# Will this change to a Trainium2 kernel pass its check?

The kernel runs 3 model parts in a row (swinl, fnetl, tinyllama) on the 8 cores of one Trainium2 chip. It is written with Tile and Bass and kept as a source tree under src/, which a build step joins into one file. The check builds it, runs it in the instruction-level simulator with the race detector on, and compares the outputs with a reference. The source before the change passes.

## The change

~~~diff
--- a/src/common/consts.py
+++ b/src/common/consts.py
@@ -6,6 +6,8 @@
     ("eighth", "x2", 16128, [128, 128], BF16),
     ("flip", "const", 768, [128, 32], BF16),
     ("ones", "const", 832, [1, 128], BF16),
+    ("pr_src", "const", 7520, [128, 2], F32),
+    ("pr_dst", "out", 9216, [128, 16], F32),
     ("neg_half", "const", 1088, [128, 2], F32),
     ("tiny", "const", 1120, [128, 8], F32),
     ("mean8", "const", 6656, [128, 128], F32),
@@ -20,6 +22,7 @@
     g, t, pool = k.nc.gpsimd, k.t, k.pool
     k.at["tiny"] = pool.mark(g.memset(t["tiny"][:], 0.0))
     g.memset(t["neg_half"][:], -0.5)
+    k.at["pr_src"] = pool.mark(g.memset(t["pr_src"][:], 0.0))
     k.at["ones"] = pool.mark(g.memset(t["ones"][:], 1.0))
     pool.then(g.memset(t["ident"][:], 0.0))
     k.at["ident"] = pool.mark(diagonal(k, t["ident"][:], -1, 0))
--- a/src/common/exchange.py
+++ b/src/common/exchange.py
@@ -10,4 +10,8 @@
         k.at[name] = got, i.ins.remote_sem_inc()
         k.at[name + "_sent"] = sent, k.nc.gpsimd.remote_dma_broadcast_local_sem_inc
         k.sent.append(k.at[name + "_sent"])
+    def probe(self, i, *marks):
+        k = self.k
+        self.send(f"probe{i}", k.t["pr_dst"][:, 2 * i : 2 * i + 2], k.t["pr_src"][:16, :], k.at["pr_src"], *marks, repeat="R b f -> S (R b) f")
+        k.pool.wait(k.at[f"probe{i}_sent"])
 
--- a/src/common/kernel.py
+++ b/src/common/kernel.py
@@ -28,6 +28,8 @@
     def close(self, done, early):
         for sem, n in self.sent:
             self.pool.wait((sem, n))
+        for i in range(8):
+            self.pool.wait(self.at[f"probe{i}"])
         self.pool.mark(self.nc.gpsimd.memset(self.t["tiny"][:, 2:3], 0.0))
         early = dict(early)
         for name in list(early):
--- a/src/common/stream.py
+++ b/src/common/stream.py
@@ -32,6 +32,7 @@
             k.sp.wait((self.ring[i], 16 * turn))
         k.nc.sync.dma_start(out=dst, in_=src).then_inc(self.ring[i], 16)
         self.begun.append((self.ring[i], 16 * (turn + 1)))
+        self.last = (self.ring[i], 16 * (turn + 1))
         if name:
             k.at[name], self.begun = self.begun, []
         return name
--- a/src/schedule.py
+++ b/src/schedule.py
@@ -62,6 +62,7 @@
     nc.gpsimd.remote_dma_hostgen_rebase()
     ln_in.transposed(k)
     consts.windows(k)
+    k.exchange.probe(0, k.at["w_v"])
     k.rank_pool = nc.gpsimd.partition_id()
 def second_loads(k):
     swinl_loads.block(k, k.rank_pool, k.at["s2"])
@@ -72,7 +73,9 @@
     k.exchange.send("x_got", k.t["x_got"][:], k.t["x_own"][:], k.at["x_own"], rearrange="R (S b) f -> S (R b) f")
     nc.scalar.preload_act_table(ACT.Gelu_apprx_tanh)
     fnetl_loads.channels(k, "sin_d", k.pool_side, k.rank_pool)
+    k.exchange.probe(1, k.at["sin_t"])
     k.stream.pieces(3, k.at["mix_got2_sent"], k.at["x_got_sent"])
+    w3 = k.stream.last
     consts.one_hot(k, 7)
     tables.spread(k, 2)
     consts.mean8(k, 3)
@@ -92,6 +95,7 @@
     ln_mid.transposed(k)
     ln_mid.send(k, "h2c")
     ln_mid.to_channels(k)
+    k.exchange.probe(2, w3)
     tables.transpose(k, (4, 5, 6))
     warm(k, 10, 7, hot(k, "w_v"))
     ln_mid.send(k, "h2de", k.at["h2cg"])
@@ -99,7 +103,9 @@
     k.pe.wait(k.at["w_up1"])
     warm(k, 8, 7, hot(k))
     mlp.up(k, "c", (4, 5, 6))
+    w2 = k.stream.last
     mlp.down_channels(k, (0, 1, 7))
+    k.exchange.probe(3, w2)
     fourier.begin(k)
     mlp.up(k, "d", (4, 5, 6))
     warm(k, 2, 0, hot(k))
@@ -123,9 +129,12 @@
     tokens.add(k, "yf", 2, 3, 6)
     tokens.first(k, 2, 3, 6, tokens.nothing, tokens.nothing, lambda: mlp.down(k, "d", 0, 0, 3, k.act))
     k.stream.pieces(3, k.at["yf2"])
+    w3 = k.stream.last
     tokens.send_transposed(k, "xT2", "x1hi", "xT2", 2, 3, 7, k.dve)
+    k.exchange.probe(4, w3)
     tokens.low_part(k, 2)
     k.stream.pieces(6, k.at["xT2_sent"])
+    w6 = k.stream.last
     tokens.begin_first(k, 0, 2, 2)
     gate_up.fold(k, 0)
     mlp.up(k, "e", (4, 5, 0))
@@ -134,6 +143,7 @@
     fnetl_mlp.down(k, 2, 2, 4, both)
     fnetl_mlp.send(k, 2)
     tokens.send_transposed(k, "xT01", "x1hi", "xT01", 0, 2, 7, k.dve)
+    k.exchange.probe(5, w6)
     mlp.down(k, "d", 0, 1, 3, k.act)
     for j, (batch, i) in enumerate((("d", 1), ("d", 2), ("e", 0), ("e", 1))):
         for n in range(2):
@@ -161,7 +171,9 @@
             fnetl_mlp.down_half(k, a, 0, n, (6, 2)[a] + n)
         fnetl_mlp.send(k, a, k.at["z"])
     mlp.finish(k, 6, k.at["y0c0"], k.at["y0c1"])
+    k.exchange.probe(6, k.at["w_up7"])
     mlp.send_rows(k)
+    k.exchange.probe(7, k.at["w_dn3_5"])
     gate_up.fold(k, 5, 6, 7)
     gate_up.matmuls(k, range(4))
     inputs.rows(k, 3)
~~~

## Review

The diff adds tiles pr_src at const offset 7520 and pr_dst at out offset 9216, eight probe sends and eight waits in close. This look opens src/common/consts.py, which the diff edits: in what form are tiles declared, and which neighbours in const lie near 7520?

~~~text
$ cat -n src/common/consts.py | sed -n '1,60p'
1	from src.common.types import ACT, BF16, F32, OP
2	PLAN = [
3	    ("ident", "const", 0, [128, 128], BF16),
4	    ("wsel", "const", 256, [128, 256], BF16),
5	    ("wsel12", "x2", 16384, [96, 180], BF16),
6	    ("eighth", "x2", 16128, [128, 128], BF16),
7	    ("flip", "const", 768, [128, 32], BF16),
8	    ("ones", "const", 832, [1, 128], BF16),
9	    ("neg_half", "const", 1088, [128, 2], F32),
10	    ("tiny", "const", 1120, [128, 8], F32),
11	    ("mean8", "const", 6656, [128, 128], F32),
12	    ("dev8", "const", 5600, [128, 128], F32),
13	    ("mod16", "x2", 16896, [16, 128], BF16),
14	    ("mod12", "x2", 17152, [12, 96], BF16),
15	    ("blk8", "x2", 17408, [8, 128], BF16),
16	]
17	def diagonal(k, out, step, base, value=1.0):
18	    return k.nc.gpsimd.affine_select(out=out, in_=out, pattern=[[step, out.shape[1]]], compare_op=OP.not_equal, fill=value, base=base, channel_multiplier=1)
19	def first(k):
20	    g, t, pool = k.nc.gpsimd, k.t, k.pool
21	    k.at["tiny"] = pool.mark(g.memset(t["tiny"][:], 0.0))
22	    g.memset(t["neg_half"][:], -0.5)
23	    k.at["ones"] = pool.mark(g.memset(t["ones"][:], 1.0))
24	    pool.then(g.memset(t["ident"][:], 0.0))
25	    k.at["ident"] = pool.mark(diagonal(k, t["ident"][:], -1, 0))
26	def reversal(k):
27	    g, t, pool = k.nc.gpsimd, k.t, k.pool
28	    pool.then(g.memset(t["flip"][:], 0.0))
29	    for i in range(4):
30	        k.at["flip"] = pool.then(diagonal(k, t["flip"][:], 1, -32 * i - 31))
31	def windows(k):
32	    g, t, pool = k.nc.gpsimd, k.t, k.pool
33	    g.memset(t["wsel"][:], 0.0)
34	    k.at["zeros"] = pool.then(g.memset(t["wsel12"][:], 0.0))
35	    for name, n in (("mod16", 16), ("mod12", 12)):
36	        out = t[name][:].rearrange("p (h b) -> p h b", b=n)
37	        k.at[name] = pool.mark(g.tensor_copy(out, t["ident"][:n, :n].unsqueeze(1).to_broadcast([n, 8, n])))
38	    out = t["blk8"][:].rearrange("p (h b) -> p h b", b=16)
39	    k.at["blk8"] = pool.mark(g.tensor_copy(out, t["ident"][:8, :8].unsqueeze(2).to_broadcast([8, 8, 16])))
40	def one_hot(k, bank):
41	    nc, t = k.nc, k.t
42	    k.take(bank)
43	    k.pe.wait(k.at["blk8"])
44	    out = k.arena.bank(bank, dtype=BF16)
45	    nc.tensor.transpose(out[:, :16], t["mod16"][:], t["ident"][:16, :16])
46	    m = k.pe.mark(nc.tensor.transpose(out[:96, 16:28], t["mod12"][:], t["ident"][:12, :12]))
47	    k.dve.wait(m, k.at["zeros"])
48	    nc.vector.tensor_copy(t["wsel"][:, 128:144], out[:, :16])
49	    k.at["consts"] = k.dve.mark(nc.vector.tensor_copy(t["wsel12"][:, 84:96], out[:96, 16:28]))
50	    k.give([k.at["consts"]], bank)
51	def mean8(k, bank):
52	    k.take(bank)
53	    k.pe.wait(k.at["mod16"])
54	    out = k.arena.bank(bank)[:, :128]
55	    k.act.wait(k.pe.mark(k.nc.tensor.matmul(out, lhsT=k.t["mod16"][:], rhs=k.t["mod16"][:], start=True, stop=True)))
56	    m = k.act.mark(k.nc.scalar.activation(k.t["mean8"][:], out, ACT.Identity, scale=0.125))
57	    k.give([m], bank)
58	    k.at["eighth"] = k.act.mark(k.nc.scalar.activation(k.t["eighth"][:], k.t["ident"][:], ACT.Identity, scale=0.125))
59	    k.dve.wait(m)
60	    k.at["mean8"] = k.dve.mark(k.nc.vector.tensor_tensor(out=k.t["dev8"][:], in0=k.t["ident"][:], in1=k.t["mean8"][:], op=OP.subtract))
~~~

Tiles are declared as name, region, byte offset, shape, type; in src/common/consts.py mean8 at 6656 spans 512 bytes per partition, to 7168, below 7520. Other neighbours are in other plans. This look follows the "const" and "out" regions of the two added rows: which declarations and region bases in src use them?

~~~text
$ grep -rnE '"(const|out)",|"const"|"out"' src
src/swinl/plan.py:11:    ("colb", "const", 1152, [128, 48], BF16),
src/swinl/plan.py:12:    ("rows", "const", 1248, [6, 128], BF16),
src/swinl/plan.py:13:    ("cols", "const", 1504, [128, 60], F32),
src/swinl/plan.py:14:    ("b_o", "const", 1760, [1, 768], BF16),
src/swinl/plan.py:15:    ("b_dn1", "const", 3296, [1, 768], BF16),
src/swinl/plan.py:16:    ("st1", "const", 4832, [128, 2, 12], F32),
src/swinl/plan.py:17:    ("mv1", "const", 4928, [128, 2, 4], F32),
src/swinl/plan.py:18:    ("mx", "const", 4960, [128, 6, 4], F32),
src/swinl/plan.py:19:    ("rs", "const", 5056, [128, 3, 8], F32),
src/swinl/plan.py:20:    ("st2", "const", 5152, [128, 12], F32),
src/swinl/plan.py:21:    ("mv2", "const", 5216, [128, 4], F32),
src/common/arena.py:3:    "const": 7680,
src/common/arena.py:10:    "out": 13312,
src/common/consts.py:3:    ("ident", "const", 0, [128, 128], BF16),
src/common/consts.py:4:    ("wsel", "const", 256, [128, 256], BF16),
src/common/consts.py:7:    ("flip", "const", 768, [128, 32], BF16),
src/common/consts.py:8:    ("ones", "const", 832, [1, 128], BF16),
src/common/consts.py:9:    ("neg_half", "const", 1088, [128, 2], F32),
src/common/consts.py:10:    ("tiny", "const", 1120, [128, 8], F32),
src/common/consts.py:11:    ("mean8", "const", 6656, [128, 128], F32),
src/common/consts.py:12:    ("dev8", "const", 5600, [128, 128], F32),
src/tinyllama/plan.py:6:    ("g_rows", "const", 7168, [16, 128], BF16),
src/tinyllama/plan.py:7:    ("g_col", "const", 7424, [128, 16], F32),
src/tinyllama/plan.py:8:    ("ms", "const", 7488, [128, 8], F32),
src/fnetl/plan.py:11:    ("b_up2b", "const", 5280, [128, 4], BF16),
src/fnetl/plan.py:12:    ("b_up2", "const", 5312, [128, 4], F32),
src/fnetl/plan.py:30:    ("z_rows", "out", 7168, [128, 1024], BF16),
~~~

The declarations showed ms at const 7488 with 8 F32 values, ending at 7520, and const of size 7680, so pr_src at 7520 to 7528 fits there. z_rows starts at out 7168 and its 2048 bytes end at 9216. The result points to src/common/arena.py for region sizes: how are regions laid out, and can other names cover out from 9216?

~~~text
$ cat -n src/common/arena.py | sed -n '1,60p'
1	from src.common.types import F32
2	ZONES = {
3	    "const": 7680,
4	    "w_in": 24576,
5	    "w_o": 9216,
6	    "w_mlp1": 9216,
7	    "w_dft": 32768,
8	    "w_mlp2": 16384,
9	    "w_l3": 69632,
10	    "out": 13312,
11	    "x2": 27488,
12	}
13	class Arena:
14	    def __init__(self, nc):
15	        self.nc, at, self.base = nc, 0, {}
16	        total = sum(ZONES.values())
17	        self.slab = nc.alloc_sbuf_tensor("arena_slab", [128, total // 4], F32)
18	        start = nc.sbuf_base - total
19	        for zone, size in ZONES.items():
20	            self.base[zone] = start + at
21	            at += size
22	        self.psum = nc.alloc_psum_tensor("arena_psum", [128, 8 * 512], F32)
23	        self.span = {}
24	    def put(self, name, zone, offset, shape, dtype):
25	        size = 4 if dtype == F32 else 2
26	        for n in shape[1:]:
27	            size *= n
28	        assert offset % 32 == 0 and offset + size <= ZONES[zone], (name, offset, size)
29	        t = self.nc.alloc_sbuf_tensor_at(name, list(shape), dtype, offset=self.base[zone] + offset)
30	        self.span[name] = self.base[zone] + offset, self.base[zone] + offset + size
31	        return t
32	    def aliases(self, name):
33	        lo, hi = self.span[name]
34	        return [n for n, (a, b) in self.span.items() if n != name and a < hi and lo < b]
35	    def bank(self, b, n=1, dtype=F32):
36	        ap = self.psum[:, b * 512 : (b + n) * 512]
37	        return ap if dtype == F32 else ap.bitcast(dtype)
~~~

The same grep result listed src/tinyllama/plan.py with g_rows, g_col and ms in const. This look reads that plan whole: does it place further tiles in the out region or near const 7520 in a form the pattern did not match?

~~~text
$ cat -n src/tinyllama/plan.py | sed -n '1,60p'
1	from src.common.types import BF16, F32
2	DRAM = [("y2g", [96, 2048], BF16, True)]
3	PLAN = [
4	    ("w_gu", "w_l3", 0, [128, 2, 16, 704], BF16),
5	    ("w_dn3", "w_l3", 45056, [128, 6, 2048], BF16),
6	    ("g_rows", "const", 7168, [16, 128], BF16),
7	    ("g_col", "const", 7424, [128, 16], F32),
8	    ("ms", "const", 7488, [128, 8], F32),
9	    ("rms_own", "w_dft", 32320, [128, 2], F32),
10	    ("rms", "w_dft", 32352, [128, 2], F32),
11	    ("square", "w_dft", 32384, [128, 128], BF16),
12	    ("zT", "w_dft", 17408, [128, 8, 128], BF16),
13	    ("th", "w_dft", 4096, [128, 704], F32),
14	    ("hid3", "w_dft", 6912, [128, 704], BF16),
15	    ("hidT3", "w_in", 4608, [128, 6, 128], BF16),
16	    ("part3", "x2", 23392, [128, 2048], BF16),
17	    ("y2", "w_in", 21248, [96, 256], BF16),
18	    ("gated", "w_dft", 8704, [128, 704], F32),
19	    ("red3", "x2", 17760, [96, 2048], BF16),
20	]
~~~

src/tinyllama/plan.py places nothing in out; the arena gives out 13312 bytes, and put asserts an offset in multiples of 32 and the zone size, neither of which rejects an alias. The earlier pattern could miss zones named another way. From arena.put and aliases: who calls these, or addresses memory by zone or offset outside the plans?

~~~text
$ grep -rnE '\.put\(|aliases\(|\.base\[|\.base\b|\.span|alloc_sbuf|ZONES|\.slab|zone' src
src/schedule.py:22:        k.put(plan)
src/common/arena.py:2:ZONES = {
src/common/arena.py:15:        self.nc, at, self.base = nc, 0, {}
src/common/arena.py:16:        total = sum(ZONES.values())
src/common/arena.py:17:        self.slab = nc.alloc_sbuf_tensor("arena_slab", [128, total // 4], F32)
src/common/arena.py:19:        for zone, size in ZONES.items():
src/common/arena.py:20:            self.base[zone] = start + at
src/common/arena.py:23:        self.span = {}
src/common/arena.py:24:    def put(self, name, zone, offset, shape, dtype):
src/common/arena.py:28:        assert offset % 32 == 0 and offset + size <= ZONES[zone], (name, offset, size)
src/common/arena.py:29:        t = self.nc.alloc_sbuf_tensor_at(name, list(shape), dtype, offset=self.base[zone] + offset)
src/common/arena.py:30:        self.span[name] = self.base[zone] + offset, self.base[zone] + offset + size
src/common/arena.py:32:    def aliases(self, name):
src/common/arena.py:33:        lo, hi = self.span[name]
src/common/arena.py:34:        return [n for n, (a, b) in self.span.items() if n != name and a < hi and lo < b]
src/common/kernel.py:17:        for name, zone, offset, shape, dtype in plan:
src/common/kernel.py:18:            self.t[name] = self.arena.put(name, zone, offset, shape, dtype)
src/common/kernel.py:34:            for other in self.arena.aliases(name) if name in self.t else ():
~~~

In the diff, probe is defined in src/common/exchange.py and send gets tile arguments, marks and repeat: how does send allocate its semaphores?

~~~text
$ cat -n src/common/exchange.py | sed -n '1,30p'
1	class Exchange:
2	    def __init__(self, k):
3	        self.k, self.n = k, 0
4	    def send(self, name, dst, src, *after, **form):
5	        k, tc = self.k, self.k.tc
6	        got, sent = tc.alloc_semaphore(f"got_{self.n}", fresh=True), tc.alloc_semaphore(f"sent_{self.n}")
7	        self.n += 1
8	        k.pool.wait(*after)
9	        i = k.nc.gpsimd.remote_dma_broadcast_einops(dst, src, remote_sem=got, local_sem=sent, **form)
10	        k.at[name] = got, i.ins.remote_sem_inc()
11	        k.at[name + "_sent"] = sent, k.nc.gpsimd.remote_dma_broadcast_local_sem_inc
12	        k.sent.append(k.at[name + "_sent"])
~~~

The close hunk of the diff lies in src/common/kernel.py and adds eight waits on remote probe counts. This look reads that file: what is k.sent, and what follows the waits in close?

~~~text
$ cat -n src/common/kernel.py | sed -n '1,75p'
1	from src.common.arena import Arena
2	from src.common.exchange import Exchange
3	from src.common.lanes import Lane
4	from src.common.stream import Side, Stream
5	class Kernel:
6	    def __init__(self, tc, ins):
7	        self.tc, self.nc, self.ins = tc, tc.nc, ins
8	        nc = tc.nc
9	        self.pe, self.act, self.dve = Lane(tc, nc.tensor, "pe"), Lane(tc, nc.scalar, "act"), Lane(tc, nc.vector, "dve")
10	        self.pool, self.sp = Lane(tc, nc.gpsimd, "pool"), Lane(tc, nc.sync, "sp")
11	        self.arena = Arena(nc)
12	        self.t, self.dram, self.at, self.sent = {}, {}, {}, []
13	        self.bank_free = {b: () for b in range(8)}
14	        self.stream, self.exchange = Stream(self), Exchange(self)
15	        self.act_side, self.pool_side, self.sp_side = Side(self, self.act, "aside"), Side(self, self.pool, "pside"), Side(self, self.sp, "sside")
16	    def put(self, plan):
17	        for name, zone, offset, shape, dtype in plan:
18	            self.t[name] = self.arena.put(name, zone, offset, shape, dtype)
19	    def put_dram(self, plan):
20	        for name, shape, dtype, shared in plan:
21	            self.dram[name] = self.nc.dram_tensor(name, list(shape), dtype, **(dict(addr_space="Shared") if shared else {}))
22	    def take(self, *banks):
23	        for b in banks:
24	            self.pe.wait(*self.bank_free[b])
25	    def give(self, marks, *banks):
26	        for b in banks:
27	            self.bank_free[b] = tuple(marks)
28	    def close(self, done, early):
29	        for sem, n in self.sent:
30	            self.pool.wait((sem, n))
31	        self.pool.mark(self.nc.gpsimd.memset(self.t["tiny"][:, 2:3], 0.0))
32	        early = dict(early)
33	        for name in list(early):
34	            for other in self.arena.aliases(name) if name in self.t else ():
35	                early.setdefault(other, early[name])
36	        rest = [self.arena.psum[:]] + [t[:] for n, t in self.t.items() if n not in early]
37	        for lane in (self.pe, self.act, self.dve, self.pool):
38	            done[lane.sem, lane.n] = list(rest)
39	        for name, marks in early.items():
40	            for sem, n in marks:
41	                done.setdefault((sem, n), []).append(self.t[name][:] if name in self.t else self.dram[name][:, :])
~~~

The arena grep showed put called through kernel.py line 18 alone, and the zone grep showed z_rows as the one earlier out tile, ending at 9216. exchange.py line 6 takes two semaphores per send. The diff makes the pool wait for w_dn3_5, w_up7 and stream marks: who loads these and what gates those loads?

~~~text
$ grep -rnE 'w_dn3|w_up7|"w_up|stream\.(pieces|add|load|put|push)|stream\.[a-z_]+\(|y0c|probe' src
src/swinl/mlp.py:10:    h, w = normalized(k, batch, True), t["w_up1"][:].rearrange("p k (c m) -> p k m c", m=HIDDEN_TILES)
src/swinl/mlp.py:11:    k.pe.wait(k.at["w_up1"], k.at["h2cg" if batch == "c" else "h2deg"])
src/swinl/mlp.py:84:    k.at[f"y0c{n}"] = copy(k, k.act, t["y0"][64:128, 384 * n : 384 * n + 384], out[64:128, :])
src/swinl/mlp.py:85:    k.give([k.at[f"y0c{n}"]], bank)
src/swinl/mlp.py:88:    to_rank0(k, "y0g", lambda r: [(rows[r], k.t["y0"][:])], [(rows[0], k.t["y0"][:])], *(k.at[f"{name}{n}"] for name in ("y0_", "y0c") for n in range(2)))
src/swinl/plan.py:9:    ("w_up1", "w_mlp1", 0, [128, 6, 384], BF16),
src/swinl/loads.py:16:    return [("w_up1", t["w_up1"][:], runs(ins["swinl_w_up"])), ("w_dn1", t["w_dn1"][:], runs(ins["swinl_w_down"]))]
src/schedule.py:31:def hot(k, name="w_up1"):
src/schedule.py:44:        k.stream.add(loads)
src/schedule.py:47:    k.stream.until("w_v")
src/schedule.py:49:    k.stream.until("w_dn1")
src/schedule.py:53:    k.stream.until("sin_t")
src/schedule.py:75:    k.stream.pieces(3, k.at["mix_got2_sent"], k.at["x_got_sent"])
src/schedule.py:98:    k.stream.pieces(2, k.at["h2cg"], k.at["x1_1"], *(k.at[f"mix_got{m}_sent"] for m in range(3)))
src/schedule.py:99:    k.pe.wait(k.at["w_up1"])
src/schedule.py:108:    k.stream.pieces(2, k.at["redc2_sent"])
src/schedule.py:125:    k.stream.pieces(3, k.at["yf2"])
src/schedule.py:128:    k.stream.pieces(6, k.at["xT2_sent"])
src/schedule.py:150:    k.stream.pieces(1, k.at["red5_sent"])
src/schedule.py:151:    k.stream.until("w_dn3_5", k.at["z_sent"])
src/schedule.py:163:    mlp.finish(k, 6, k.at["y0c0"], k.at["y0c1"])
src/tinyllama/down.py:14:        k.pe.wait(k.at[f"hidT3_{m // 3}"], k.at[f"w_dn3_{m}"])
src/tinyllama/down.py:17:            inst = nc.tensor.matmul(k.arena.bank(b), lhsT=t["hidT3"][:w, m, :], rhs=t["w_dn3"][:w, m, 512 * n : 512 * n + 512], start=False, stop=m == HID_TILES - 1)
src/tinyllama/plan.py:5:    ("w_dn3", "w_l3", 45056, [128, 6, 2048], BF16),
src/tinyllama/loads.py:3:    w, src = k.t["w_dn3"], k.ins["tinyllama_w_down"]
src/tinyllama/loads.py:4:    return [(f"w_dn3_{m}", w[: min(128, 704 - 128 * m), m, :], src[128 * m : min(128 * m + 128, 704), :]) for m in range(6)]
src/tinyllama/gate_up.py:7:        lo, hi, ready = w[:, :, kt, :], w[:, :, 8 + kt, :], (k.at[f"w_gate{kt}"], k.at[f"w_up{kt}"], k.at["g_col"])
src/fnetl/mlp.py:7:    w_up = t["w_up2"][:].rearrange("p k (c m) -> p k m c", m=4)
src/fnetl/mlp.py:8:    k.pe.wait(k.at["w_up2"], k.at[name])
src/fnetl/plan.py:8:    ("w_up2", "w_mlp2", 0, [128, 8, 512], BF16),
src/fnetl/loads.py:7:    return [("w_up2", k.t["w_up2"][:], tiled(k.ins["fnetl_w_m0up"])), ("w_dn2", k.t["w_dn2"][:], runs(k.ins["fnetl_w_m0down"]))]
~~~

src/schedule.py line 151 issues the w_dn3_5 load behind z_sent, and in src/tinyllama/down.py line 14 waits for the load mark of each w_dn3 piece and line 17 reads w_dn3. Open hazards: a pool wait ahead of what a load or a consumer needs, semaphore supply, counts and remote writes. From the w_dn3 lines: what does down.py do with those tiles and its results?

~~~text
$ cat -n src/tinyllama/down.py | sed -n '1,50p'
1	from src.common.lanes import copy
2	from src.tinyllama.config import HID_TILES
3	BANKS = (6, 7, 0, 1)
4	SUM = 4
5	def residual(k, chunks):
6	    t = k.t
7	    k.take(*(BANKS[n] for n in chunks))
8	    k.pe.wait(k.at["z_rows"], k.at["eighth"])
9	    for n in chunks:
10	        k.nc.tensor.matmul(k.arena.bank(BANKS[n]), lhsT=t["eighth"][:], rhs=t["z_rows"][:, 512 * (n % 2) : 512 * (n % 2) + 512], start=True, stop=False)
11	def matmuls(k, tiles):
12	    nc, t = k.nc, k.t
13	    for m in tiles:
14	        k.pe.wait(k.at[f"hidT3_{m // 3}"], k.at[f"w_dn3_{m}"])
15	        w = 64 if m == HID_TILES - 1 else 128
16	        for n, b in enumerate(BANKS):
17	            inst = nc.tensor.matmul(k.arena.bank(b), lhsT=t["hidT3"][:w, m, :], rhs=t["w_dn3"][:w, m, 512 * n : 512 * n + 512], start=False, stop=m == HID_TILES - 1)
18	            if m == HID_TILES - 1:
19	                send(k, n, k.pe.mark(inst))
20	def send(k, n, ready):
21	    t, lane, c = k.t, (k.dve, k.act)[n % 2], slice(512 * n, 512 * n + 512)
22	    lane.wait(ready)
23	    done = copy(k, lane, t["part3"][:, c], k.arena.bank(BANKS[n]))
24	    k.give([done], BANKS[n])
25	    k.exchange.send(f"red3_{n}", t["red3"][:, c], t["part3"][32:, c], done, rearrange="R (S b) f -> S (R b) f")
26	def sums(k):
27	    nc, t = k.nc, k.t
28	    k.take(SUM)
29	    y = k.arena.bank(SUM)[:96, :256]
30	    for n in range(8):
31	        k.pe.wait(k.at[f"red3_{n // 2}"])
32	        inst = nc.tensor.matmul(y, lhsT=t["wsel12"][:, 84 - 12 * n : 180 - 12 * n], rhs=t["red3"][:, 256 * n : 256 * n + 256], start=n == 0, stop=n == 7)
33	    k.dve.wait(k.pe.mark(inst))
34	    done = copy(k, k.dve, t["y2"][:], y)
35	    k.give([done], SUM)
36	    k.exchange.send("y2g", k.dram["y2g"][:, :].rearrange("t (n c) -> t n c", n=8), t["y2"][:], done, repeat="R (n b) f -> S (R b) n f", sizes={"n": 8})
~~~

down.py lines 20 to 25 send red3 from part3 after the copy; the probe rows touch neither tile. part3 at x2 23392 ends at 27488, inside its zone. The diff sets self.last in src/common/stream.py: are ring counts unique per turn, and what does the sync engine wait for before each load?

~~~text
$ cat -n src/common/stream.py | sed -n '1,75p'
1	RING = 4
2	HEAD = 10
3	PIECE = 4096
4	class Stream:
5	    def __init__(self, k):
6	        self.k, self.n, self.queue, self.begun = k, 0, [], []
7	        self.ring = [k.tc.alloc_semaphore(f"load_{i}") for i in range(RING + HEAD)]
8	    def add(self, loads):
9	        for name, dst, src in loads:
10	            rows = dst.shape[1] if len(dst.shape) == 3 else 1
11	            step = rows
12	            while step > 1 and 2 * step * dst.shape[-1] > PIECE:
13	                step = -(-step // 2)
14	            for lo in range(0, rows, step):
15	                hi = min(lo + step, rows)
16	                part = (dst, src) if rows == 1 else (dst[:, lo:hi, :], src[:, lo:hi, :])
17	                self.queue.append((name if hi == rows else None, *part))
18	    def until(self, last, *after):
19	        self.k.sp.wait(*after)
20	        while self.issue() != last:
21	            pass
22	    def pieces(self, n, *after):
23	        self.k.sp.wait(*after)
24	        for _ in range(n):
25	            self.issue()
26	    def issue(self):
27	        k = self.k
28	        name, dst, src = self.queue.pop(0)
29	        i, turn = (RING + self.n, 0) if self.n < HEAD else ((self.n - HEAD) % RING, (self.n - HEAD) // RING)
30	        self.n += 1
31	        if turn:
32	            k.sp.wait((self.ring[i], 16 * turn))
33	        k.nc.sync.dma_start(out=dst, in_=src).then_inc(self.ring[i], 16)
34	        self.begun.append((self.ring[i], 16 * (turn + 1)))
35	        if name:
36	            k.at[name], self.begun = self.begun, []
37	        return name
38	class Side:
39	    def __init__(self, k, lane, name):
40	        self.k, self.lane, self.name, self.n = k, lane, name, 0
41	    def load(self, parts, *after):
42	        sem = self.k.tc.alloc_semaphore(f"{self.name}_{self.n}")
43	        self.n += 1
44	        self.lane.wait(*after)
45	        for dst, src in parts:
46	            self.lane.e.dma_start(out=dst, in_=src).then_inc(sem, 16)
47	        return sem, 16 * len(parts)
~~~

Still open is whether a pool wait in a probe blocks what the loads need. The diff inserts probes in src/schedule.py: in what program order do loads, sends and probes stand there?

~~~text
$ cat -n src/schedule.py | sed -n '100,179p'
100	    warm(k, 8, 7, hot(k))
101	    mlp.up(k, "c", (4, 5, 6))
102	    mlp.down_channels(k, (0, 1, 7))
103	    fourier.begin(k)
104	    mlp.up(k, "d", (4, 5, 6))
105	    warm(k, 2, 0, hot(k))
106	def fnetl(k):
107	    t, both = k.t, (k.dve, k.act)
108	    k.stream.pieces(2, k.at["redc2_sent"])
109	    for i in range(3):
110	        fourier.add(k, i)
111	    warm(k, 2, 0, hot(k))
112	    fourier.send_rows(k)
113	    fourier.positions(k, 2, 1, 7, k.act)
114	    warm(k, 2, 0, hot(k))
115	    fourier.channels(k, 2, 0, both)
116	    fourier.send(k, 2)
117	    fourier.positions(k, 0, 2, 2, k.dve)
118	    warm(k, 5, 7, hot(k))
119	    tokens.begin_first(k, 2, 3, 6)
120	    for a in range(2):
121	        fourier.channels(k, a, (4, 0)[a], both)
122	        fourier.send(k, a)
123	    tokens.add(k, "yf", 2, 3, 6)
124	    tokens.first(k, 2, 3, 6, tokens.nothing, tokens.nothing, lambda: mlp.down(k, "d", 0, 0, 3, k.act))
125	    k.stream.pieces(3, k.at["yf2"])
126	    tokens.send_transposed(k, "xT2", "x1hi", "xT2", 2, 3, 7, k.dve)
127	    tokens.low_part(k, 2)
128	    k.stream.pieces(6, k.at["xT2_sent"])
129	    tokens.begin_first(k, 0, 2, 2)
130	    gate_up.fold(k, 0)
131	    mlp.up(k, "e", (4, 5, 0))
132	    tokens.add(k, "yf", 0, 2, 2)
133	    tokens.first(k, 0, 2, 2, lambda: fnetl_mlp.up(k, "xT2", (4, 5, 0, 1)), tokens.nothing, tokens.nothing)
134	    fnetl_mlp.down(k, 2, 2, 4, both)
135	    fnetl_mlp.send(k, 2)
136	    tokens.send_transposed(k, "xT01", "x1hi", "xT01", 0, 2, 7, k.dve)
137	    mlp.down(k, "d", 0, 1, 3, k.act)
138	    for j, (batch, i) in enumerate((("d", 1), ("d", 2), ("e", 0), ("e", 1))):
139	        for n in range(2):
140	            mlp.down(k, batch, i, n, (0, 1, 4, 5)[(2 * j + n) % 4], (k.act, k.dve)[n])
141	    for a in range(2):
142	        tokens.low_part(k, a)
143	    tokens.begin_second(k, 2, 3, 6)
144	    mlp.send_parts(k, k.at["red2_2"])
145	    tokens.add(k, "red2_", 2, 3, 6)
146	    tokens.second_statistics(k, 2, 3, 6, tokens.nothing, lambda: mlp.critical_rows(k, 0, 0), lambda: mlp.critical_rows(k, 1, 1))
147	    tokens.second(k, 2, 3, 6)
148	    warm(k, 2, 7, hot(k))
149	    tokens.send_transposed(k, "z", "y1o", "xT2", 2, 3, 7, k.dve)
150	    k.stream.pieces(1, k.at["red5_sent"])
151	    k.stream.until("w_dn3_5", k.at["z_sent"])
152	    inputs.squares(k)
153	    inputs.scale(k, 6)
154	    gate_up.fold(k, 1, 2)
155	    fnetl_mlp.up(k, "xT01", (2, 3, 0, 1))
156	def tinyllama(k):
157	    inputs.sort(k)
158	    gate_up.fold(k, 3, 4)
159	    for a in range(2):
160	        for n in range(2):
161	            fnetl_mlp.down_half(k, a, 0, n, (6, 2)[a] + n)
162	        fnetl_mlp.send(k, a, k.at["z"])
163	    mlp.finish(k, 6, k.at["y0c0"], k.at["y0c1"])
164	    mlp.send_rows(k)
165	    gate_up.fold(k, 5, 6, 7)
166	    gate_up.matmuls(k, range(4))
167	    inputs.rows(k, 3)
168	    gate_up.matmuls(k, (4, 5))
169	    gate_up.matmuls(k, (6, 7), (0,))
170	    gate_up.silu(k, 0)
171	    gate_up.matmuls(k, (6, 7), (1,))
172	    gate_up.silu(k, 1)
173	    down.residual(k, (0, 1))
174	    tokens.begin_second(k, 0, 2, 3)
175	    gate_up.transpose(k, 0, 2)
176	    down.residual(k, (2, 3))
177	    down.matmuls(k, range(3))
178	    gate_up.transpose(k, 1, 4)
179	    tokens.add(k, "red2_", 0, 2, 3)
~~~

stream.py lines 29 to 34 answered the ring question: each turn waits for the previous turn before its 16 increments. schedule.py lines 150 and 151 place loads ahead of probes 6 and 7. exchange.py line 6 asks for a fresh got semaphore per send: what limits on semaphores, outstanding sends or descriptors does lib state?

~~~text
$ grep -rnE 'fresh|(out of|too many|no free|exhaust|at most|capacity|outstanding|ring is full|in flight).*(sem|remote|descriptor|dma|send)|hostgen.*(limit|max|assert|raise)|MAX_[A-Z_]*(SEM|REMOTE|DESC)' lib/concourse
(library or docs, not printed)
~~~

The lib grep showed that tile_rust.pyi lines 734 to 748 describe a finite supply of fresh ids and bass.py names a per-block descriptor bound, but no value for either, so semaphore and descriptor supply stays open. The bytes and the ring counts are settled from read lines. Does the changed kernel pass the check?

## Verdict

1. The change adds pr_src, pr_dst, eight broadcast probes gated by load marks, a pool wait for each local send, and eight arrival waits in Kernel.close.
2. Memory: ms ends at const 7488 + 8*4 = 7520; pr_src ends at 7528, below 7680. z_rows, the one earlier out row found over src, ends at 7168 + 2048 = 9216; pr_dst ends at 9216 + 16*4 = 9280, below 13312.
3. Source data: consts.first marks the pr_src memset, and each probe waits for that mark.
4. Counts: stream.py lines 29 to 34 let a later turn issue on a ring after 16*turn is reached, so the 16*(turn+1) that last stores is met by its own load. Each probe has its own two semaphores.
5. Deadlock: schedule.py line 128 issues its loads after xT2_sent, whose send stands earlier, at line 126; line 151 gates the last loads with z_sent, from line 149, ahead of probes 6 and 7. The loads at lines 125, 128, 150 and 151 stand before the probes that wait for later marks. Lines before 100 were not read, so probes 0 to 2 are weighed as likely safe.
6. End: close waits for the arrivals before its pool mark, so remote writes of pr_dst are covered.
7. Open: the supply of fresh semaphores (8 more) and send descriptors was not read. This supply weighs most and is likely enough. Outcome: the kernel passes.

Forecast: passes.

## The check

~~~text
tile_stack_swinl_fnetl_tinyllama.py: 37 modules, 1573 lines
Relative error of output 0 in the simulator: 4.289e-03
Relative error of output 1 in the simulator: 5.456e-03
Relative error of output 2 in the simulator: 6.962e-03
1 passed
~~~

## What the pass rests on

The check passed with output errors of 4.289e-03 to 6.962e-03, so the open semaphore and descriptor supply sufficed. The close loop over probe arrivals is the added order that ends each remote write of pr_dst. What do the docs or lib say happens to an arrival that nothing waits for before the end?

~~~text
$ grep -rnE 'never waited|nobody waits|no one waits|not waited|unwaited|still in flight|kernel end|end of the kernel|remote (write|semaphore).*(race|wait)|landed' docs
(library or docs, not printed)
~~~

The mark that close takes stands behind the arrival waits in the changed src/common/kernel.py. How does the changed close read, and which lines of it hand pr_dst to the end of the block?

~~~text
$ cat -n src/common/kernel.py | sed -n '26,46p'
26	        for b in banks:
27	            self.bank_free[b] = tuple(marks)
28	    def close(self, done, early):
29	        for sem, n in self.sent:
30	            self.pool.wait((sem, n))
31	        for i in range(8):
32	            self.pool.wait(self.at[f"probe{i}"])
33	        self.pool.mark(self.nc.gpsimd.memset(self.t["tiny"][:, 2:3], 0.0))
34	        early = dict(early)
35	        for name in list(early):
36	            for other in self.arena.aliases(name) if name in self.t else ():
37	                early.setdefault(other, early[name])
38	        rest = [self.arena.psum[:]] + [t[:] for n, t in self.t.items() if n not in early]
39	        for lane in (self.pe, self.act, self.dve, self.pool):
40	            done[lane.sem, lane.n] = list(rest)
41	        for name, marks in early.items():
42	            for sem, n in marks:
43	                done.setdefault((sem, n), []).append(self.t[name][:] if name in self.t else self.dram[name][:, :])
~~~

The docs gave no line on an arrival that nothing waits for; docs/trainium-docs/engines/05-dma-engines.md line 152 warned of two DMAs in flight on one semaphore. kernel.py lines 31 to 40 tie pr_dst to the pool mark after the arrival waits. Does the race detector object when the two added close lines are gone?

The arrival waits in Kernel.close guard the end of life of pr_dst. Cores write each other's pr_dst, and kernel.py lines 38 to 40 hand that tile to the block's end with the pool mark that follows these waits. A wait on the local send count says nothing of what other cores send here. Without the loop no shown line orders the incoming writes before the end of the block, so the race detector should report either the remote write or its unwaited semaphore.

~~~diff
--- a/src/common/kernel.py
+++ b/src/common/kernel.py
@@ -28,8 +28,6 @@
     def close(self, done, early):
         for sem, n in self.sent:
             self.pool.wait((sem, n))
-        for i in range(8):
-            self.pool.wait(self.at[f"probe{i}"])
         self.pool.mark(self.nc.gpsimd.memset(self.t["tiny"][:, 2:3], 0.0))
         early = dict(early)
         for name in list(early):
~~~

The check should fail with the race detector's report on pr_dst or on a got semaphore of a probe: an incoming remote write or increment is unordered with the end of the block. The build likely succeeds.

~~~text
tile_stack_swinl_fnetl_tinyllama.py: 37 modules, 1571 lines
E   concourse.bass_interp.WorkerRaceCondition: Worker process crashed during simulation: 1 (exit code 1), 2 (exit code 1), 3 (exit code 1), 4 (exit code 1), 5 (exit code 1), 6 (exit code 1), 7 (exit code 1), 8 (exit code 1)
E   Worker 1 raised bass_rust.SemaphoreRace: Pool (I-3936) clears semaphore 126:got_0 from 16 to 0 but is not ordered after these increments of it, which may then land after it:
E     core 0 (I-397) (incremented it to 2)
E     core 2 (I-397) (incremented it to 4)
E     core 7 (I-397) (incremented it to 6)
E     core 4 (I-397) (incremented it to 8)
E     core 3 (I-397) (incremented it to 10)
E     core 6 (I-397) (incremented it to 12)
E     core 5 (I-397) (incremented it to 14)
E     core 1 (I-397) (incremented it to 16)
E   (The other workers' errors are in this exception's `raised`, and on stderr.)
1 failed
~~~

## Why

The change passes with the loop in Kernel.close (src/common/kernel.py) that makes the pool lane wait for the arrivals of probe0 to probe7. The wait inside probe is on its sent semaphore, not on got. With the loop removed, worker 1 raised SemaphoreRace: Pool clears got_0 from 16 to 0 and is not ordered after eight increments, one from each core; got_0 is likely that of probe 0. The report names neither pr_dst nor another semaphore, and no run isolates a single wait of the loop, the tile offsets, the stream marks or the places of the probes. To carry away: in these runs the increments of got_0, likely from the sends of probe 0, raced at its clear when close did not wait for them, and passed when it did.

Read before the verdict: src/common/consts.py:1-60, src/common/arena.py:1-60, src/tinyllama/plan.py:1-60, src/common/exchange.py:1-30, src/common/kernel.py:1-75, src/tinyllama/down.py:1-50, src/common/stream.py:1-75, src/schedule.py:100-179.
